# Will this change to a Trainium2 kernel pass its check?

The kernel runs 3 model parts in a row (aimv2, helium, llama1b) on the 8 cores of one Trainium2 chip. It is written with Tile and Bass and kept as a source tree under src/, which a build step joins into one file. The check builds it, runs it in the instruction-level simulator with the race detector on, and compares the outputs with a reference. The source before the change passes.

## The change

~~~diff
--- a/src/aimv2/stages.py
+++ b/src/aimv2/stages.py
@@ -31,9 +31,6 @@
             h_loads.raw(nc, A, W, K.ins, name)
         h_loads.output(nc, A, W, K.ins)
         l_loads.cache(nc, A, W, K.ins, "K")
-        l_loads.weights(nc, A, W, K.ins)
-        l_loads.side(nc, A, W, K.ins, "v")
-        l_loads.cache(nc, A, W, K.ins, "V")
     K.warm(12)
     with K.section("aimv2_output") as (nc, A, L, W, R):
         n = projection.residual(nc, A, L, W, R)
@@ -83,7 +80,10 @@
     K.X.move(K.A["a_uT0"][:, :, :, :], K.A["a_u0"][:, :, :], repeat="R p k t -> S p R k t")
 def last_loads(K):
     with K.section("last_loads") as (nc, A, L, W, R):
-        l_loads.side(nc, A, W, K.ins, "k")
+        for which in ("k", "v"):
+            l_loads.side(nc, A, W, K.ins, which)
+        l_loads.weights(nc, A, W, K.ins)
+        l_loads.cache(nc, A, W, K.ins, "V")
         l_loads.output(nc, A, W, K.ins)
 def close(K):
     with K.section("aimv2_close") as (nc, A, L, W, R):
--- a/src/schedule.py
+++ b/src/schedule.py
@@ -28,15 +28,16 @@
         helium.turn_weights(K, 0)
         helium.mix(K, 0)
         aimv2.rows(K, 1)
-        llama.merge(K)
         K.warm(14)
         helium.scout(K)
         helium.send(K, 0)
+        aimv2.result(K, 0)
+        aimv2.result(K, 1)
         helium.project(K, 1)
+        llama.merge(K)
         llama.gain(K)
         llama.keys(K, range(0, 4))
         helium.turn(K, 1)
-        llama.pairs(K, "V")
         llama.project(K)
         llama.keys(K, range(4, 8))
         llama.place(K)
@@ -48,13 +49,12 @@
         llama.exponents(K)
         helium.divide(K, 2)
         llama.divide(K)
+        llama.pairs(K, "V")
         helium.output(K, 0)
         helium.mix(K, 1)
         helium.turn_weights(K, 2)
         llama.turn_weights(K)
         helium.mix(K, 2)
-        aimv2.result(K, 0)
-        aimv2.result(K, 1)
         llama.mix(K)
         store(K, outs[0][:, :].rearrange("(i p) n -> p i n", p=128), K.A["a_y0A"][:, :, :])
         store_block(K, outs, 0)
~~~

## Review

The diff moves three Llama load calls from ahead of the section aimv2_output to last_loads, moves both aimv2.result calls earlier, and delays llama.merge and llama.pairs for V. This look from the second hunk asks what order of stages src/schedule.py gives around these calls, and where last_loads itself stands.

~~~text
$ cat -n src/schedule.py | sed -n '1,75p'
1	from src.aimv2 import config as a_config
2	from src.aimv2 import stages as aimv2
3	from src.common import consts, kit
4	from src.helium import config as h_config
5	from src.helium import stages as helium
6	from src.llama1b import config as l_config
7	from src.llama1b import stages as llama
8	def run(tc, ins, outs):
9	    K = kit.Kit(tc, ins, (consts.TENSORS, a_config.TENSORS, h_config.TENSORS, l_config.TENSORS))
10	    with K.exchanges():
11	        aimv2.attention(K)
12	        llama.constants(K)
13	        aimv2.output(K)
14	        aimv2.first_up(K)
15	        aimv2.down(K, 0, 0)
16	        aimv2.down(K, 0, 1)
17	        aimv2.second_up(K)
18	        aimv2.last_loads(K)
19	        aimv2.down(K, 1, 0)
20	        aimv2.down(K, 1, 1)
21	        helium.project(K, 0)
22	        helium.turn(K, 0)
23	        llama.pairs(K, "K")
24	        aimv2.rows(K, 0)
25	        aimv2.close(K)
26	        helium.scores(K, 0)
27	        helium.divide(K, 0)
28	        helium.turn_weights(K, 0)
29	        helium.mix(K, 0)
30	        aimv2.rows(K, 1)
31	        llama.merge(K)
32	        K.warm(14)
33	        helium.scout(K)
34	        helium.send(K, 0)
35	        helium.project(K, 1)
36	        llama.gain(K)
37	        llama.keys(K, range(0, 4))
38	        helium.turn(K, 1)
39	        llama.pairs(K, "V")
40	        llama.project(K)
41	        llama.keys(K, range(4, 8))
42	        llama.place(K)
43	        for i in (1, 2):
44	            helium.scores(K, i)
45	        llama.scores(K)
46	        helium.divide(K, 1)
47	        helium.turn_weights(K, 1)
48	        llama.exponents(K)
49	        helium.divide(K, 2)
50	        llama.divide(K)
51	        helium.output(K, 0)
52	        helium.mix(K, 1)
53	        helium.turn_weights(K, 2)
54	        llama.turn_weights(K)
55	        helium.mix(K, 2)
56	        aimv2.result(K, 0)
57	        aimv2.result(K, 1)
58	        llama.mix(K)
59	        store(K, outs[0][:, :].rearrange("(i p) n -> p i n", p=128), K.A["a_y0A"][:, :, :])
60	        store_block(K, outs, 0)
61	        llama.output(K)
62	        helium.output(K, 1)
63	        helium.output(K, 2)
64	        store_block(K, outs, 1)
65	        llama.total(K)
66	        store_block(K, outs, 2)
67	        store(K, outs[2][:, :], K.A["l_y2"][:, :])
68	def store(K, out, src):
69	    with K.tc.If(K.pid == 0):
70	        K.nc.sync.dma_start(out=out, in_=src)
71	def store_block(K, outs, i):
72	    store(K, outs[1][i * 128:(i + 1) * 128, :], K.A[f"h_y1A{i}"][:, :, :].rearrange("p r n -> p (r n)"))
~~~

The printed run order puts aimv2.last_loads at line 18, after second_up, and the old merge at line 31 before helium.scout and send. This look, at the file of the first hunk, asks what aimv2's stages do: sections, releases and exchanges.

~~~text
$ cat -n src/aimv2/stages.py | sed -n '1,80p'
1	from src.aimv2 import close as closing
2	from src.aimv2 import config, front, loads
3	from src.aimv2 import mlp as hidden
4	from src.aimv2 import output as projection
5	from src.common import norms, pe
6	from src.helium import angles, fold
7	from src.helium import loads as h_loads
8	from src.llama1b import loads as l_loads
9	def attention(K):
10	    with K.section("aimv2_attention") as (nc, A, L, W, R):
11	        nc.scalar.preload_act_table_set(norms.TABLES)
12	        loads.first(nc, A, W, K.ins, K.table)
13	        norms.constants(nc, A, L)
14	        loads.output(nc, A, W, K.ins, 0)
15	        K.pid = nc.sync.partition_id()
16	        loads.second(nc, A, W, K.ins, K.pid)
17	        loads.output(nc, A, W, K.ins, 1)
18	        loads.third(nc, A, W, K.ins, K.table)
19	        h_loads.small(nc, A, W, K.ins)
20	        l_loads.small(nc, A, W, K.ins)
21	        front.run(nc, A, L, W, R)
22	    K.X.move(K.A["a_mixS"][:, :, :], K.A["a_mixT"][:, :], rearrange="R e (S t) -> S e R t", sizes=dict(R=8, S=8, t=64))
23	def output(K):
24	    with K.section("helium_twice") as (nc, A, L, W, R):
25	        angles.twice(nc, A, L, W)
26	    with K.section("quiet_loads") as (nc, A, L, W, R):
27	        W.depth = 2
28	        h_loads.raw(nc, A, W, K.ins, "q")
29	        loads.fourth(nc, A, W, K.ins)
30	        for name in ("k", "v"):
31	            h_loads.raw(nc, A, W, K.ins, name)
32	        h_loads.output(nc, A, W, K.ins)
33	        l_loads.cache(nc, A, W, K.ins, "K")
34	        l_loads.weights(nc, A, W, K.ins)
35	        l_loads.side(nc, A, W, K.ins, "v")
36	        l_loads.cache(nc, A, W, K.ins, "V")
37	    K.warm(12)
38	    with K.section("aimv2_output") as (nc, A, L, W, R):
39	        n = projection.residual(nc, A, L, W, R)
40	        for g in range(2):
41	            s = projection.project(nc, A, L, R, g, n)
42	        pe.warm(nc, A, L, 2)
43	        n = projection.factor(nc, A, L, R, A["a_sq"], A["a_rs"][:, :], s, 1024, config.EPS)
44	        for h in range(2):
45	            projection.spread(nc, A, L, h, n)
46	        nc.scalar.preload_act_table_set("silu_and_others")
47	        L.ends(A, pe="a_wo a_mixS a_sq ones consts", act="a_xrT a_x1 a_sq a_rs eps", dve="a_xrT a_x1 a_xg a_g a_rs")
48	    for h in range(2):
49	        K.X.move(K.A[f"a_hmT{h}"][:, :, :, :], K.A[f"a_hm{h}"][:, :, :], repeat="R p k t -> S p R k t")
50	    with K.section("helium_fold_q") as (nc, A, L, W, R):
51	        fold.gains(nc, A, L, W)
52	        fold.chunks(nc, A, L, W, "q", range(8))
53	        L.ends(A, dve="h_g2 h_g")
54	        angles.turn(nc, A, L, R)
55	        pe.warm(nc, A, L, 24)
56	def send(K, h, p):
57	    K.X.move(K.A[f"a_rp{h}{p}"][:, :, :, :], K.A[f"a_yp{h}{p}"][:, :, :, :].rearrange("p s k t -> p (s k t)"),
58	             rearrange="R p (S k t) -> S p R k t", sizes=dict(R=8, S=8, k=4, t=32))
59	def down(K, h, p):
60	    with K.section(f"aimv2_down{h}{p}") as (nc, A, L, W, R):
61	        hidden.down(nc, A, L, R, h, p, 0)
62	        if h == 0:
63	            fold.chunks(nc, A, L, W, "k", range(4 * p, 4 * p + 4))
64	        L.ends(A, pe=f"a_wd a_hid{h}")
65	    send(K, h, p)
66	def first_up(K):
67	    with K.section("aimv2_up0") as (nc, A, L, W, R):
68	        for h, m in ((0, 0), (0, 1), (0, 2), (1, 0)):
69	            hidden.up(nc, A, L, R, h, m)
70	        L.ends(A, pe="a_wg a_wu a_hmT0 a_hmT1", act="a_sil0 a_sil1", dve="a_sil1 a_hid1")
71	def second_up(K):
72	    with K.section("aimv2_up1") as (nc, A, L, W, R):
73	        for m in (1, 2):
74	            hidden.up(nc, A, L, R, 1, m)
75	            fold.chunks(nc, A, L, W, "v", range(4 * m - 4, 4 * m))
76	        nc.scalar.preload_act_table_set(norms.TABLES)
77	        pe.warm(nc, A, L, 6)
78	        for p in range(2):
79	            s = closing.reduce(nc, A, L, R, 0, p)
80	        closing.norm(nc, A, L, R, 0, s)
~~~

The lines showed sections, queue loads and fold calls through line 80, but the view stopped before last_loads, close, rows and result. This look, following from the same file, asks what those four contain and which tiles and exchanges they touch.

~~~text
$ cat -n src/aimv2/stages.py | sed -n '78,135p'
78	        for p in range(2):
79	            s = closing.reduce(nc, A, L, R, 0, p)
80	        closing.norm(nc, A, L, R, 0, s)
81	        L.ends(A, pe="a_wg a_wu a_hmT1 a_rp00 a_rp01 a_sq0 ones consts", act="a_sil1 a_y0 a_sq0 a_rs0 eps",
82	               dve="a_y0 a_rs0 a_x1")
83	    K.X.move(K.A["a_uT0"][:, :, :, :], K.A["a_u0"][:, :, :], repeat="R p k t -> S p R k t")
84	def last_loads(K):
85	    with K.section("last_loads") as (nc, A, L, W, R):
86	        l_loads.side(nc, A, W, K.ins, "k")
87	        l_loads.output(nc, A, W, K.ins)
88	def close(K):
89	    with K.section("aimv2_close") as (nc, A, L, W, R):
90	        for p in range(2):
91	            s = closing.reduce(nc, A, L, R, 1, p)
92	        closing.norm(nc, A, L, R, 1, s)
93	        L.ends(A, pe="a_rp10 a_rp11 a_sq1 ones consts", act="a_y1 a_sq1 a_rs1 eps", dve="a_y1 a_rs1 a_x1")
94	    K.X.move(K.A["a_uT1"][:, :, :, :], K.A["a_u1"][:, :, :], repeat="R p k t -> S p R k t")
95	def rows(K, h):
96	    with K.section(f"aimv2_rows{h}") as (nc, A, L, W, R):
97	        closing.rows(nc, A, L, R, h)
98	        L.ends(A, pe=f"a_y{h} consts")
99	    if h == 0:
100	        K.X.move(K.A["h_x20"][:, 0, :], K.A["a_rows0"][16:32, :, :].rearrange("t c n -> t (c n)"), rearrange="R t (S n) -> S (R t) n",
101	                 sizes=dict(S=8))
102	    else:
103	        K.X.move(K.A["h_x21"][:, :, :], K.A["a_rows1"][:, :, :].rearrange("t c n -> t (c n)"),
104	                 rearrange="R (i t) (S n) -> S (R t) i n", sizes=dict(i=2, t=16, S=8))
105	def result(K, h):
106	    y0, rows = K.A["a_y0A"], K.A[f"a_rows{h}"]
107	    K.X.to_first(y0[:, 2 * h:2 * h + 2, :], lambda r: [(y0[16 * r:16 * r + 16, 2 * h + i, :], rows[16 * i:16 * i + 16, 0, :]) for i in range(2)])
~~~

The diff moves l_loads.weights, l_loads.side and l_loads.cache, whose import from src.llama1b appears at line 8 of src/aimv2/stages.py. This look asks which functions src/llama1b defines and which tiles, sections and exchanges their stages name.

~~~text
$ grep -rnE '^def |section\(|\.move\(|\.ends\(|W\.|dma_start' src/llama1b
src/llama1b/stages.py:7:def constants(K):
src/llama1b/stages.py:8:    with K.section("llama1b_constants") as (nc, A, L, W, R):
src/llama1b/stages.py:10:def pairs(K, which):
src/llama1b/stages.py:11:    with K.section("llama1b_pairs") as (nc, A, L, W, R):
src/llama1b/stages.py:14:def keys(K, which):
src/llama1b/stages.py:15:    with K.section("llama1b_keys") as (nc, A, L, W, R):
src/llama1b/stages.py:18:def merge(K):
src/llama1b/stages.py:19:    with K.section("llama1b_merge") as (nc, A, L, W, R):
src/llama1b/stages.py:23:def gain(K):
src/llama1b/stages.py:24:    with K.section("llama1b_gain") as (nc, A, L, W, R):
src/llama1b/stages.py:26:def project(K):
src/llama1b/stages.py:27:    with K.section("llama1b_project") as (nc, A, L, W, R):
src/llama1b/stages.py:29:def place(K):
src/llama1b/stages.py:30:    with K.section("llama1b_place") as (nc, A, L, W, R):
src/llama1b/stages.py:32:def scores(K):
src/llama1b/stages.py:33:    with K.section("llama1b_scores") as (nc, A, L, W, R):
src/llama1b/stages.py:35:def exponents(K):
src/llama1b/stages.py:36:    with K.section("llama1b_exponents") as (nc, A, L, W, R):
src/llama1b/stages.py:38:def divide(K):
src/llama1b/stages.py:39:    with K.section("llama1b_divide") as (nc, A, L, W, R):
src/llama1b/stages.py:41:def turn_weights(K):
src/llama1b/stages.py:42:    with K.section("llama1b_turn") as (nc, A, L, W, R):
src/llama1b/stages.py:44:def mix(K):
src/llama1b/stages.py:45:    with K.section("llama1b_mix") as (nc, A, L, W, R):
src/llama1b/stages.py:47:def output(K):
src/llama1b/stages.py:48:    with K.section("llama1b_output") as (nc, A, L, W, R):
src/llama1b/stages.py:51:def total(K):
src/llama1b/stages.py:52:    with K.section("llama1b_total") as (nc, A, L, W, R):
src/llama1b/mix.py:2:def turn(nc, A, L, R):
src/llama1b/mix.py:10:    L.ends(A, pe="l_p consts", act="l_pT")
src/llama1b/mix.py:11:def run(nc, A, L, R):
src/llama1b/mix.py:26:    L.ends(A, pe="l_V2 l_pT l_vx l_dg", dve="l_M")
src/llama1b/output.py:2:def parts(nc, A, L, R, at):
src/llama1b/output.py:14:def residual(nc, A, L, R):
src/llama1b/output.py:27:def total(nc, A, L, R, banks):
src/llama1b/project.py:7:def gain(nc, A, L):
src/llama1b/project.py:13:    L.ends(A, act="h_x3A l_sq", dve="h_x3A l_h l_g l_sq l_s16")
src/llama1b/project.py:14:def run(nc, A, L, R):
src/llama1b/project.py:23:    L.ends(A, pe="l_h l_w l_s16 l_ones", act="l_rs eps")
src/llama1b/rope.py:4:def turn(nc, A, L, R, bank, q, rs):
(66 lines in all)
~~~

The section list showed L.ends of l_V2 and l_vx at mix.py:26 and of l_w at project.py:23, but not where those tiles are placed or loaded. This look asks where l_V, l_vx, l_w and a_y0A are defined, written and read.

~~~text
$ grep -rnE 'l_V|l_vx|l_w\b|"l_w"|a_y0A|a_rows' src
src/aimv2/stages.py:100:        K.X.move(K.A["h_x20"][:, 0, :], K.A["a_rows0"][16:32, :, :].rearrange("t c n -> t (c n)"), rearrange="R t (S n) -> S (R t) n",
src/aimv2/stages.py:103:        K.X.move(K.A["h_x21"][:, :, :], K.A["a_rows1"][:, :, :].rearrange("t c n -> t (c n)"),
src/aimv2/stages.py:106:    y0, rows = K.A["a_y0A"], K.A[f"a_rows{h}"]
src/aimv2/config.py:22:        (f"a_u{_h}", (128, 8, 16 + 16 * _h), BF), (f"a_uT{_h}", (128, 8, 8, 16 + 16 * _h), BF), (f"a_rows{_h}", (32, 2, 1024), BF),
src/aimv2/config.py:26:TENSORS += [("a_y0A", (128, 4, 1024), BF)]
src/aimv2/close.py:34:        evac.copy(nc, L, "dve" if c else "act", A[f"a_rows{h}"][:, 0, c * 512:(c + 1) * 512], A.f32(bank)[0:32, :])
src/aimv2/close.py:38:    L.dve.up(nc.vector.tensor_copy(out=A[f"a_rows{h}"][:, 1, :], in_=A[f"a_rows{h}"][:, 0, :]))
src/aimv2/close.py:39:    L.ends(A, act=f"a_rows{h}", dve=f"a_rows{h}")
src/schedule.py:59:        store(K, outs[0][:, :].rearrange("(i p) n -> p i n", p=128), K.A["a_y0A"][:, :, :])
src/common/kit.py:4:RECEIVED = ("a_mixS", "a_hmT0", "a_hmT1", "a_rp00", "a_rp01", "a_rp10", "a_rp11", "a_uT0", "a_uT1", "a_y0A", "h_x20", "h_x21", "h_scoutA", "h_x3A",
src/common/layout.py:3:     ("a_sil0", "a_sil1", "a_hid0", "a_hid1", "l_K2", "l_V", "l_w")),
src/common/layout.py:4:    (("a_p",), ("a_yp00", "a_yp01"), ("a_rows0",)),
src/common/layout.py:5:    (("a_pT",), ("a_yp10", "a_yp11"), ("a_rows1",)),
src/common/layout.py:8:     ("h_qb", "h_t2", "h_qr", "h_p0", "h_p1", "h_p2", "l_wk", "l_pT", "l_dg", "l_vx", "l_M", "l_kn", "l_a", "l_b")),
src/common/layout.py:10:    (("a_wg", "a_wu", "a_wd"), ("l_V2", "l_yp", "l_qk", "l_v"), ("l_y2",)),
src/llama1b/mix.py:14:    new = A["l_vx"][:, :, :].rearrange("p two e -> p (two e)")
src/llama1b/mix.py:17:        pairs = [(A["l_V2"][:, a, j, :, :].rearrange("p two e -> p (two e)"), A["l_pT"][:, j, cols]) for j in range(4)]
src/llama1b/mix.py:26:    L.ends(A, pe="l_V2 l_pT l_vx l_dg", dve="l_M")
src/llama1b/config.py:6:    ("l_w", (128, 16, 384), BF), ("l_wk", (128, 16, 64), BF), ("l_wv", (128, 16, 64), BF), ("l_wo", (128, 2, 2048), BF),
src/llama1b/config.py:8:    ("l_K", (128, 16, 4, 64), BF), ("l_V", (128, 16, 4, 64), BF), ("l_K2", (128, 8, 4, 2, 64), BF), ("l_V2", (128, 8, 4, 2, 64), BF),
src/llama1b/config.py:12:    ("l_vx", (64, 2, 64), BF), ("l_stat", (64, 8), F32), ("l_p", (64, 512), BF), ("l_pT", (128, 4, 64), BF),
src/llama1b/project.py:22:    q = L.pe.up(pe.group(nc, A.f32(bank)[0:16, 0:384], ((A["l_h"][:, j, :], A["l_w"][:, j, :]) for j in range(16))))
src/llama1b/project.py:23:    L.ends(A, pe="l_h l_w l_s16 l_ones", act="l_rs eps")
src/llama1b/rope.py:43:    evac.copy(nc, L, "act", A["l_vx"][:, :, :], vx.unsqueeze(1).to_broadcast((64, 2, 64)))
src/llama1b/rope.py:46:    L.act.last(A["l_vx"])
src/llama1b/cache.py:13:    W.hold(nc.vector, "l_w" + which)
src/llama1b/cache.py:15:    L.dve.up(nc.vector.tensor_copy(out=A["l_w"][:, :, at:at + 64], in_=A["l_w" + which][:, :, :]))
src/llama1b/cache.py:16:    L.dve.last(A["l_w"], A["l_w" + which])
src/llama1b/loads.py:13:            W.load("l_w", ins["llama1b_w_q"][:, :].rearrange("(r q n) m -> q n r m", r=8, n=2)[:, n, 4 * c:4 * c + 4, :],
src/llama1b/loads.py:14:                   part=A["l_w"][:, 8 * c + n:8 * c + 8:2, 0:256], key=("l_w", n, c))
src/llama1b/loads.py:16:    W.load("l_w" + which, ins["llama1b_w_" + which][:, :].rearrange("(r q n) m -> q r (n m)", r=8, n=2),
src/llama1b/loads.py:17:           part=A["l_w" + which][:, :, :].rearrange("q (r n) m -> q r (n m)", n=2))
~~~

The grep gave the shapes in the two config files, the load lines of l_w, and lines 3, 4, 5, 8 and 10 of src/common/layout.py, where l_K2, l_V and l_w stand beside a_sil0 and a_hid1. This look asks who shares memory with l_V, l_w, l_V2 and a_rows.

~~~text
$ cat -n src/common/layout.py | sed -n '1,45p'
1	REGIONS = (
2	    (("a_x", "a_hs", "a_hT", "a_wq", "a_wk", "a_wv", "a_qT", "a_kT", "a_v", "a_mixT"),
3	     ("a_sil0", "a_sil1", "a_hid0", "a_hid1", "l_K2", "l_V", "l_w")),
4	    (("a_p",), ("a_yp00", "a_yp01"), ("a_rows0",)),
5	    (("a_pT",), ("a_yp10", "a_yp11"), ("a_rows1",)),
6	    (("a_wo",), ("l_KT", "l_wo")),
7	    (("h_wq", "h_wk", "h_wv"),
8	     ("h_qb", "h_t2", "h_qr", "h_p0", "h_p1", "h_p2", "l_wk", "l_pT", "l_dg", "l_vx", "l_M", "l_kn", "l_a", "l_b")),
9	    (("l_K",), ("h_pT1", "h_pT2", "l_p")),
10	    (("a_wg", "a_wu", "a_wd"), ("l_V2", "l_yp", "l_qk", "l_v"), ("l_y2",)),
11	)
~~~

src/common/layout.py lines 1-11 only list regions: l_V and l_w stand in the group after that of a_x, and l_V2 in the group after that of a_wg. The open question is how W orders loads and waits; this look asks where W, its hold and load, and depth are defined and used.

~~~text
$ grep -rnE 'def (load|hold|section|warm|move|to_first|last|ends|up|need|flush|wait)\b|class |W\.(depth|hold|queue)|\.last\(A\["l_(V|K)' src
src/aimv2/stages.py:27:        W.depth = 2
src/aimv2/norm.py:6:    W.hold(nc.vector, ("a_g2", 0), ("a_g2", 1))
src/aimv2/norm.py:11:    W.hold(nc.scalar, ("a_x", i))
src/aimv2/norm.py:18:    W.hold(nc.tensor, "ident")
src/aimv2/output.py:7:    W.hold(nc.tensor, *(("a_xr", i) for i in range(4)))
src/aimv2/mlp.py:6:def up(nc, A, L, R, h, m):
src/aimv2/qkv.py:11:        W.hold(nc.tensor, "a_w" + name)
src/common/kit.py:6:class Kit:
src/common/kit.py:21:    def warm(self, count):
src/common/kit.py:25:    def section(self, name):
src/common/arena.py:9:class Arena:
src/common/stream.py:1:class Stream:
src/common/stream.py:8:    def load(self, name, src, part=None, key=None, queue=None):
src/common/stream.py:22:    def hold(self, engine, *keys):
src/common/lanes.py:2:class Lane:
src/common/lanes.py:5:    def up(self, ins, by=1):
src/common/lanes.py:9:    def hold(self, engine, n):
src/common/lanes.py:13:    def last(self, *tensors):
src/common/lanes.py:15:class Lanes:
src/common/lanes.py:20:    def ends(self, A, **names):
src/common/lanes.py:25:    def section(self, name):
src/common/ring.py:1:class Ring:
src/common/exchange.py:6:class Exchange:
src/common/exchange.py:12:    def move(self, out, src, **pattern):
src/common/exchange.py:16:    def to_first(self, out, pairs):
src/common/pe.py:11:def warm(nc, A, L, count):
src/build.py:43:class Module:
src/build.py:112:            self.edit(n.lineno, line.index(n.name.encode(), line.index(b"class " if isinstance(n, ast.ClassDef) else b"def ", n.col_offset) + 4), n.name, self.prefix + n.name)
src/build.py:158:def load(name):
src/llama1b/cache.py:7:    W.hold(nc.gpsimd, ("l_cs", 0), ("l_cs", 1))
src/llama1b/cache.py:13:    W.hold(nc.vector, "l_w" + which)
src/llama1b/cache.py:18:    W.hold(nc.vector, ("l_" + which, 2 * c), ("l_" + which, 2 * c + 1))
src/llama1b/cache.py:32:    lane.last(A["l_KT"])
src/llama1b/cache.py:33:    L.pe.last(A["l_K2"], A["consts"])
src/helium/angles.py:3:    W.hold(nc.gpsimd, ("h_cs", 0), ("h_cs", 1))
src/helium/fold.py:6:    W.hold(nc.vector, "h_g2")
src/helium/fold.py:13:    W.hold(nc.vector, *loads.keys(name))
~~~

The grep placed load at stream.py:8 and hold at stream.py:22, and gave the holds of nc.vector in cache.py:13 and 18. This look asks which semaphore and queue a load uses, how depth throttles it, and what hold waits for.

~~~text
$ cat -n src/common/stream.py | sed -n '1,40p'
1	class Stream:
2	    def __init__(self, nc, A, lanes):
3	        self.nc, self.A, self.lanes = nc, A, lanes
4	        self.at, self.ticket, self.past, self.sent, self.depth = 0, {}, set(), [], len(lanes.loads)
5	    def open(self):
6	        self.past |= set(self.ticket)
7	        self.ticket, self.sent = {}, []
8	    def load(self, name, src, part=None, key=None, queue=None):
9	        engine = queue or self.nc.sync
10	        lane = self.lanes.loads[self.at % len(self.lanes.loads)]
11	        self.at += 1
12	        if lane.n:
13	            lane.hold(engine, lane.n)
14	        if len(self.sent) >= self.depth:
15	            before, n = self.sent[-self.depth]
16	            before.hold(engine, n)
17	        dst = self.A[name][:] if part is None else part
18	        lane.up(engine.dma_start(out=dst, in_=src), 16)
19	        self.sent.append((lane, lane.n))
20	        self.ticket[key or name] = (lane, lane.n)
21	        lane.last(self.A[name])
22	    def hold(self, engine, *keys):
23	        for key in keys:
24	            assert key in self.ticket or key in self.past, key
25	            if key in self.ticket:
26	                lane, n = self.ticket[key]
27	                lane.hold(engine, n)
~~~

In stream.py hold waits just for keys of the current section; open at lines 5-7 drops earlier tickets, so later sections depend on something else, which these lines did not show. This look asks what Lanes.section, last and ends in lanes.py do at a section's end.

~~~text
$ cat -n src/common/lanes.py | sed -n '1,60p'
1	from contextlib import contextmanager
2	class Lane:
3	    def __init__(self, home, name):
4	        self.home, self.sem, self.n, self.seen = home, home.tc.alloc_semaphore(name), 0, {}
5	    def up(self, ins, by=1):
6	        ins.then_inc(self.sem, by)
7	        self.n += by
8	        return self.n
9	    def hold(self, engine, n):
10	        if n > self.seen.get(engine.engine, 0):
11	            engine.wait_ge(self.sem, n)
12	            self.seen[engine.engine] = n
13	    def last(self, *tensors):
14	        self.home.done.setdefault((self.sem, self.n), []).extend(t[:] for t in tensors)
15	class Lanes:
16	    def __init__(self, tc, loads):
17	        self.tc, self.done = tc, None
18	        self.pe, self.act, self.dve, self.pool = (Lane(self, n) for n in ("pe", "act", "dve", "pool"))
19	        self.loads = [Lane(self, f"load{i}") for i in range(loads)]
20	    def ends(self, A, **names):
21	        for lane, text in names.items():
22	            if text:
23	                getattr(self, lane).last(*(A[name] for name in text.split()))
24	    @contextmanager
25	    def section(self, name):
26	        lanes = [self.pe, self.act, self.dve, self.pool, *self.loads]
27	        for lane in lanes:
28	            lane.n, lane.seen = 0, {}
29	        self.done = {}
30	        with self.tc.tile_critical(name=name, done=self.done):
31	            yield
32	            for lane in lanes:
33	                if lane.n:
34	                    self.done.setdefault((lane.sem, lane.n), [])
35	        self.done = None
~~~

Lanes.section at lanes.py:25-35 hands Tile the done map of (semaphore, count) to tensors, and resets counts at entry. Open is whether merge and pairs wait on each load that moved and record each access; this look asks what cache.py:1-34 does with l_w, l_V and l_V2.

~~~text
$ cat -n src/llama1b/cache.py | sed -n '1,36p'
1	from src.common import consts, evac, pe
2	def constants(nc, A, L):
3	    L.pool.up(nc.gpsimd.memset(A["l_Q"][:, :], 0.0))
4	    L.pool.up(nc.gpsimd.memset(A["l_ones"][:, :], 1.0))
5	    L.pool.last(A["l_Q"], A["l_ones"])
6	def angles(nc, A, L, W):
7	    W.hold(nc.gpsimd, ("l_cs", 0), ("l_cs", 1))
8	    for c in range(2):
9	        L.pool.up(nc.gpsimd.tensor_copy(out=A["l_cos"][:, c, :], in_=A["l_cs"][:, 0, :]))
10	        L.pool.up(nc.gpsimd.tensor_scalar_mul(A["l_sin"][:, c, :], A["l_cs"][:, 1, :], 1.0 if c else -1.0))
11	    L.pool.last(A["l_cs"], A["l_cos"], A["l_sin"])
12	def merge(nc, A, L, W, which):
13	    W.hold(nc.vector, "l_w" + which)
14	    at = 256 if which == "k" else 320
15	    L.dve.up(nc.vector.tensor_copy(out=A["l_w"][:, :, at:at + 64], in_=A["l_w" + which][:, :, :]))
16	    L.dve.last(A["l_w"], A["l_w" + which])
17	def pairs(nc, A, L, W, which, c):
18	    W.hold(nc.vector, ("l_" + which, 2 * c), ("l_" + which, 2 * c + 1))
19	    src = A["l_" + which][:, 8 * c:8 * c + 8, :, :].rearrange("p (a two) j e -> p a two j e", two=2)
20	    L.dve.up(nc.vector.tensor_copy(out=A[f"l_{which}2"][:, 4 * c:4 * c + 4, :, :, :].rearrange("p a j two e -> p a two j e"), in_=src))
21	    L.dve.last(A["l_" + which], A[f"l_{which}2"])
22	def turn(nc, A, L, R, a, on, at):
23	    L.dve.hold(nc.tensor, at)
24	    bank = R.take(nc.tensor)
25	    out = A.f32(bank)
26	    n = L.pe.up(pe.turn(nc, [out[:, j * 128:(j + 1) * 128] for j in range(4)],
27	                        [A["l_K2"][:, a, j, :, :].rearrange("p two e -> p (two e)") for j in range(4)], consts.get(A, "ident")))
28	    lane = L.dve if on == "dve" else L.act
29	    L.pe.hold(nc.vector if on == "dve" else nc.scalar, n)
30	    evac.copy(nc, L, on, A["l_KT"][:, a, :], out)
31	    R.free(bank, lane)
32	    lane.last(A["l_KT"])
33	    L.pe.last(A["l_K2"], A["consts"])
~~~

cache.py:13-21 shows merge and pairs copying on nc.vector and recording l_w, l_V and l_V2, so those need Tile's order across sections. Still open is the earlier aimv2.result; this look, from exchange.py:6-16 in the grep, asks which queue, semaphore and count to_first and move use.

~~~text
$ cat -n src/common/exchange.py | sed -n '1,60p'
1	from contextlib import contextmanager
2	from concourse.mybir import EngineType as E
3	from concourse.replica_groups import get_cc_xor_peer_info
4	GROUPS = [list(range(8))]
5	NODE = 128
6	class Exchange:
7	    def __init__(self, tc, handle):
8	        self.tc, self.handle, self.used = tc, handle, 0
9	    def slot(self):
10	        self.used += 1
11	        return self.handle.sems[self.used - 1]
12	    def move(self, out, src, **pattern):
13	        sem = self.slot()
14	        inc = self.handle.remote_dma_broadcast_einops(out, src, remote_sem=sem, **pattern)
15	        self.handle.wait_inc(sem, inc, acquire=[out])
16	    def to_first(self, out, pairs):
17	        sem, total = self.slot(), sum(bin(peer(r, r).peer_dma_mask).count("1") * len(pairs(r)) for r in range(8))
18	        for arm in self.tc.SwitchCoreId([E.Pool], n=NODE):
19	            rank = arm.logical % 8
20	            to = peer(arm.logical, rank)
21	            for dst, src in pairs(rank):
22	                self.handle.remote_dma(dst, src, remote_sem=sem, pid=to.peer_pid, routing_id=to.peer_routing_id,
23	                                       dma_engine_mask=to.peer_dma_mask)
24	            if rank == 0:
25	                self.handle.wait_inc(sem, total, acquire=[out])
26	def peer(core, distance):
27	    return get_cc_xor_peer_info(core, distance)
28	@contextmanager
29	def opened(tc, outs, count):
30	    with tc.collective(replica_groups=GROUPS, shared_outs=outs, sems=count) as handle:
31	        yield Exchange(tc, handle)
~~~

exchange.py:13-25 gives each move and to_first its own slot, so an earlier result shares no count. Open is how the regions of layout.py change tenants, since a_sil0 may now touch line 3's second group before l_w; this look asks that of Arena, found by grep at arena.py:9.

~~~text
$ cat -n src/common/arena.py | sed -n '1,60p'
1	from src.common import layout
2	from src.common.dtypes import BF, F32
3	BASE = 16512
4	def width(shape, dtype):
5	    n = 2 if dtype == BF else 4
6	    for s in shape[1:]:
7	        n *= s
8	    return (n + 31) // 32 * 32
9	class Arena:
10	    def __init__(self, nc):
11	        self.nc, self.end, self.t, self.ready = nc, BASE, {}, {}
12	        self.banks = [nc.alloc_psum_tensor(f"bank{i}", (128, 512), F32) for i in range(8)]
13	    def place(self, name, shape, dtype=BF):
14	        t = self.nc.alloc_sbuf_tensor_at(name, tuple(shape), dtype, offset=self.end)
15	        self.end += width(shape, dtype)
16	        self.t[name] = t
17	        return t
18	    def plan(self, *tables):
19	        todo = {name: (shape, dtype) for table in tables for name, shape, dtype in table}
20	        for generations in layout.REGIONS:
21	            start = top = self.end
22	            for names in generations:
23	                self.end = start
24	                for name in names:
25	                    self.place(name, *todo.pop(name))
26	                top = max(top, self.end)
27	            self.end = top
28	        for name, (shape, dtype) in todo.items():
29	            self.place(name, shape, dtype)
30	    def __getitem__(self, name):
31	        return self.t[name]
32	    def f32(self, b):
33	        return self.banks[b][:, :]
34	    def bf16(self, b):
35	        return self.banks[b][:, :].bitcast(BF)
~~~

arena.py:13-29 answers that tenants have fixed addresses: no access moves a generation, and tensor sizes stay unchanged. Hazards: shared bytes, lost load waits, load counts, exchange counts, Pool or sync order. Tile's own use of the done map and the queues chosen in the Llama loads were not read, so they remain open, weighed as likely harmless.

## Verdict

1. The change moves the loads of l_w, l_wv and l_V to last_loads, delays merge and pairs V, and advances both results.
2. Memory: layout.py:2-3 puts l_V and l_w in the generation after that of a_x; arena.py:20-27 fixes offsets, so later loads add no overlap. l_V2 (layout.py:10) is in the generation after that of a_wd and before that of l_y2; pairs V still lies after aimv2.down and before llama.mix and total.
3. Lost waits: stream.py:22-27 waits only on tickets of the current section; before and after the change, merge and pairs are later sections, ordered by the done map (stream.py:21, cache.py:16, 21). last_loads at schedule.py:18 precedes both. merge precedes project, and pairs V precedes mix, which reads l_V2 (mix.py:17).
4. Counts: lanes.py:27-34 restarts counts per section; stream.py:12-13 waits before a load lane is reused within a section. Tile's handling of the restart was not read: open, likely sound.
5. Exchanges: exchange.py:13 and 17 take a separate slot each. On rank 0 the wait_inc call at line 25 stands after its sends; result follows rows 0 and 1, so no peer likely needs a later send from rank 0.
6. The weightiest risk is a sync or Pool queue blocked by earlier waits: the loads need earlier stages alone in the printed order, but load queues were not read. It likely comes out without a cycle.

Forecast: passes.

## The check

~~~text
tile_stack_aimv2_helium_llama1b.py: 43 modules, 1398 lines
Relative error of output 0 in the simulator: 3.955e-03
Relative error of output 1 in the simulator: 6.541e-03
Relative error of output 2 in the simulator: 7.869e-03
1 passed
~~~

## What the pass rests on

The run answered the question: it passed, with three printed relative errors. Open from the review are the load queues and Tile's use of the done map. This look, from the loads.py lines in the l_w grep, asks on which queue and with which keys l_V, l_w and the output load.

~~~text
$ cat -n src/llama1b/loads.py | sed -n '1,40p'
1	def small(nc, A, W, ins):
2	    W.load("l_g", ins["llama1b_g_a"][:].rearrange("(r q n) -> q r n", r=8, n=2), part=A["l_g"][:, :].rearrange("q (r n) -> q r n", n=2))
3	    for c, name in enumerate(("llama1b_cos", "llama1b_sin")):
4	        W.load("l_cs", ins[name][0:1, :].to_broadcast((16, 32)), part=A["l_cs"][:, c, :], key=("l_cs", c))
5	def cache(nc, A, W, ins, which):
6	    src = ins[f"llama1b_{which.lower()}_past"][:, 0, :, :].rearrange("b (p j) e -> p b j e", j=4)
7	    for c in range(4):
8	        part = slice(4 * c, 4 * c + 4)
9	        W.load("l_" + which, src[:, part, :, :], part=A["l_" + which][:, part, :, :], key=("l_" + which, c))
10	def weights(nc, A, W, ins):
11	    for n in range(2):
12	        for c in range(2):
13	            W.load("l_w", ins["llama1b_w_q"][:, :].rearrange("(r q n) m -> q n r m", r=8, n=2)[:, n, 4 * c:4 * c + 4, :],
14	                   part=A["l_w"][:, 8 * c + n:8 * c + 8:2, 0:256], key=("l_w", n, c))
15	def side(nc, A, W, ins, which):
16	    W.load("l_w" + which, ins["llama1b_w_" + which][:, :].rearrange("(r q n) m -> q r (n m)", r=8, n=2),
17	           part=A["l_w" + which][:, :, :].rearrange("q (r n) m -> q r (n m)", n=2))
18	def output(nc, A, W, ins):
19	    w = ins["llama1b_w_o"][:, :].rearrange("(a p) n -> p a n", p=128)
20	    for c in range(4):
21	        cols = slice(512 * c, 512 * c + 512)
22	        W.load("l_wo", w[:, :, cols], part=A["l_wo"][:, :, cols], key=("l_wo", c))
~~~

The done map remains open from lanes.py:30, where Lanes.section passes it to tile_critical. This look asks whether lib/concourse/tile.py defines tile_critical and describes what done promises for tensors listed under several semaphore counts.

~~~text
$ grep -rnE 'def tile_critical|done\b' lib/concourse/tile.py
(library or docs, not printed)
~~~

loads.py:5-22 shows every listed load with no queue argument, so on nc.sync, l_V in four quarters under four keys; lib/concourse/tile.py has no tile_critical definition with done. This look asks which file and lines of the libraries define tile_critical and its done argument.

~~~text
$ grep -rnE tile_critical lib/concourse
(library or docs, not printed)
~~~

The grep pointed to lib/concourse/tile_rust.pyi, line 849, for the definition of tile_critical. Does its text there say how done treats a tensor that several semaphore counts list, and one whose last accesses are not all listed?

~~~text
$ cat -n lib/concourse/tile_rust.pyi | sed -n '845,924p'
(library or docs, not printed)
~~~

Those stub lines gave a signature for tile_critical with done as a map from semaphore and count to accesses, but no rule for tensors listed several times or left out. This look, from that argument's name, asks whether docs/ states the rule.

~~~text
$ grep -rnE 'done=|`done`|done map|in done' docs
(library or docs, not printed)
~~~

02-tile.md:147 answers that where more than one key of done lists a tile, the tile counts as finished once each of those keys has been reached; stream.py:21 lists l_V once for each of the four quarters. Does the check fail when just the last quarter, key ("l_V", 3), leaves that list?

stream.py:21 lists l_V under the semaphore and count of each quarter that loads.py:7-9 loads. pairs V lies in a later section, where the hold at cache.py:18 finds its keys in past and adds no wait. The listing therefore carries the order between the moved loads and the vector copy. Without it for quarter 3, Tile should count l_V as finished after three quarters, and the copy of l_V columns 12 to 15 to l_V2 should read memory that nothing orders after its DMA: a race reported by the detector.

~~~diff
--- a/src/common/stream.py
+++ b/src/common/stream.py
@@ -18,7 +18,8 @@
         lane.up(engine.dma_start(out=dst, in_=src), 16)
         self.sent.append((lane, lane.n))
         self.ticket[key or name] = (lane, lane.n)
-        lane.last(self.A[name])
+        if key != ("l_V", 3):
+            lane.last(self.A[name])
     def hold(self, engine, *keys):
         for key in keys:
             assert key in self.ticket or key in self.past, key
~~~

The build likely accepts the patch, and the simulator's race detector likely reports a RaceCondition on l_V between the DMA of quarter 3 in last_loads and the vector copy of pairs V.

~~~text
tile_stack_aimv2_helium_llama1b.py: 43 modules, 1399 lines
E   concourse.bass_interp.WorkerRaceCondition: Worker process crashed during simulation: 1 (exit code 1), 2 (exit code 1), 3 (exit code 1), 4 (exit code 1), 5 (exit code 1), 6 (exit code 1), 7 (exit code 1), 8 (exit code 1)
E   Worker 1 raised bass_rust.RaceCondition: Single-core race (core 0)
E   READ(timed_kernel/l_V_109) without proper synchronization with prior op WRITE(timed_kernel/l_V_109) that updates load5 to 80, but this READ only waited on load5 >= 64. The prior op is SDMA packets on HWDGE queue of SP (qSPDynamicHW) engines 0,1,2,3,4,5,6,7,8,9,10,11,12,13,14,15 (#50 on engine 0).
E   Prior Instruction I-1248 :  SP DMACopy wait:S[load5]>=64 out=[dt.bfloat16@timed_kernel/l_V_109_set+3072:[[4096, 128], [256, 4], [1, 256]]] in=[dt.bfloat16@llama1b_v_past_set+393216:[[256, 128], [32768, 4], [1, 256]]] queue=qSPDynamicHW mode=Copy oob_is_err=True cce_op=AluOpType.bypass single_packet=False ant_dge_precooked=True  update:S[load5]+=16 layer=timed_kernel
E   Current Instruction I-2455 : DVE TensorCopy out=[dt.bfloat16@timed_kernel/l_V2_146_set+2048:[[4096, 128], [512, 4], [64, 2], [128, 4], [1, 64]]] in=[dt.bfloat16@timed_kernel/l_V_109_set+2048:[[4096, 128], [1, 2048]]]  update:S[dve]++1 layer=timed_kernel
E   Prior WRITE AP: PhysicalAccessPattern(ap=[[4096, 128], [256, 4], [1, 256]], offset=3072, dtype=dt.bfloat16, dynamic_ap_info=None, memref='timed_kernel/l_V_109', memsetref='timed_kernel/l_V_109_set', shape_register=None, bass_ap=None)
E   Current READ AP: PhysicalAccessPattern(ap=[[4096, 128], [1, 2048]], offset=2048, dtype=dt.bfloat16, dynamic_ap_info=None, memref='timed_kernel/l_V_109', memsetref='timed_kernel/l_V_109_set', shape_register=None, bass_ap=None)
E   Shadow view of prior WRITE:670
E   Shadow view of current READ:1290
E   Prior Instruction Traceback:
E     File "test_sim_stack_aimv2_helium_llama1b.py", line 1161, in test_tile_stack_aimv2_helium_llama1b
E       _rtest()
E     File "test_sim_stack_aimv2_helium_llama1b.py", line 867, in test_tile_stack_aimv2_helium_llama1b
E       _ret = tile_stack_aimv2_helium_llama1b_kernel(tc, ins, outs)
E     File "src/main.py:14, in tile_stack_aimv2_helium_llama1b_kernel
E       schedule__run(tc, ins, outs)
E     File "src/schedule.py:18, in schedule__run
E       aimv2_stages__last_loads(K)
E     File "src/aimv2/stages.py:86, in aimv2_stages__last_loads
E       llama1b_loads__cache(nc, A, W, K.ins, "V")
E     File "src/llama1b/loads.py:9, in llama1b_loads__cache
E       W.load("l_" + which, src[:, part, :, :], part=A["l_" + which][:, part, :, :], key=("l_" + which, c))
E     File "src/common/stream.py:18, in load
E       lane.up(engine.dma_start(out=dst, in_=src), 16)
E   Current Instruction Traceback:
E     File "test_sim_stack_aimv2_helium_llama1b.py", line 1161, in test_tile_stack_aimv2_helium_llama1b
E       _rtest()
E     File "test_sim_stack_aimv2_helium_llama1b.py", line 867, in test_tile_stack_aimv2_helium_llama1b
E       _ret = tile_stack_aimv2_helium_llama1b_kernel(tc, ins, outs)
E     File "src/main.py:14, in tile_stack_aimv2_helium_llama1b_kernel
E       schedule__run(tc, ins, outs)
E     File "src/schedule.py:52, in schedule__run
E       llama1b_stages__pairs(K, "V")
E     File "src/llama1b/stages.py:13, in llama1b_stages__pairs
E       llama1b_cache__pairs(nc, A, L, W, which, c)
E     File "src/llama1b/cache.py:20, in llama1b_cache__pairs
E       L.dve.up(nc.vector.tensor_copy(out=A[f"l_{which}2"][:, 4 * c:4 * c + 4, :, :, :].rearrange("p a j two e -> p a two j e"), in_=src))
E   caused by RuntimeError: in instruction I-2455: OpDebugInfo(OpDebugInfoData { op_name: None, tensorizer_id: None, filename: Some("tile_stack_aimv2_helium_llama1b.py"), lineno: Some(1070), bass_funcname: Some("llama1b_cache__pairs"), kernel_name: Some("test_tile_stack_aimv2_helium_llama1b:timed_kernel"), 
E   (The other workers' errors are in this exception's `raised`, and on stderr.)
1 failed
~~~

## Why

The changed kernel passed. Its loads of l_V stand in last_loads, and pairs V is a later section, where the hold at cache.py:18 finds no current ticket and adds no wait. For l_V the order comes from stream.py:21, which lists the tile in the done map for each quarter's load; by 02-tile.md:147 a tile that several keys list counts as finished once each is reached. With quarter 3 alone unlisted, the detector raised RaceCondition: the DVE copy to l_V2 had waited for load5 >= 64, and the SP DMA write brings load5 to 80. The runs isolate neither the listings of l_w and l_wv nor the moves themselves.

Here the old and the changed source, both listing l_V for all four quarter loads, passed, and the version without the last listing raced at the copy.

Read before the verdict: src/schedule.py:1-75, src/aimv2/stages.py:1-80, src/aimv2/stages.py:78-135, src/common/layout.py:1-45, src/common/stream.py:1-40, src/common/lanes.py:1-60, src/llama1b/cache.py:1-36, src/common/exchange.py:1-60, src/common/arena.py:1-60.
